# Will this change to a Trainium2 kernel pass its check?

The kernel runs 3 model parts in a row (llama1b, internvit, internlm) on the 8 cores of one Trainium2 chip. It is written with Tile and Bass and kept as a source tree under src/, which a build step joins into one file. The check builds it, runs it in the instruction-level simulator with the race detector on, and compares the outputs with a reference. The source before the change passes.

## The change

~~~diff
--- a/src/common/consts.py
+++ b/src/common/consts.py
@@ -6,8 +6,9 @@
     nc, a, pool = e.nc, e.arena, e.pool
     one, low, dig = a.x1[:, 0:128], a.x1[:, 128:256], a.x1[:, 256:384].rearrange("p (i b) -> p i b", b=8)
     nc.gpsimd.memset(one, 1.0)
-    pool.wait(pool.mark(nc.gpsimd.memset(low, 0.0)))
-    e.at["queued"] = pool.mark(diagonal(nc, dig, one.rearrange("p (i b) -> p i b", b=8), [[-1, 16], [-16, 8]]))
+    e.at["queued"] = pool.mark(nc.gpsimd.memset(low, 0.0))
+    pool.wait(e.at["queued"])
+    diagonal(nc, dig, one.rearrange("p (i b) -> p i b", b=8), [[-1, 16], [-16, 8]])
     pool.wait(pool.mark(diagonal(nc, one, one, [[-1, 128]])))
     e.at["ident"] = pool.mark(nc.gpsimd.tensor_copy(out=a.ident[:], in_=one))
     e.at["eps"] = pool.mark(nc.gpsimd.memset(a.eps[:], 1e-6))
@@ -16,10 +17,12 @@
     e.at["mask"] = pool.mark(nc.gpsimd.tensor_copy(out=a.mask[:], in_=low))
     for place, value in ((a.z, 0.0), (a.v[:, :, :, 64:65], 1.0), (a.vecrows, 0.0)):
         nc.gpsimd.memset(place[:], value)
-    pool.mark(nc.gpsimd.memset(a.pick[:], 0.0))
+    e.at["fills"] = pool.mark(nc.gpsimd.memset(a.pick[:], 0.0))
+def pads(e):
+    nc, a, pool = e.nc, e.arena, e.pool
     pool.settle()
     for place, value in ((a.kT[64:128], 0.0), (a.kT[64:65], 1.0), (a.qT[64:128], 0.0)):
-        e.at["pads"] = e.at["fills"] = pool.mark(nc.gpsimd.memset(place, value))
+        e.at["pads"] = pool.mark(nc.gpsimd.memset(place, value))
         pool.settle()
 def bias_rows(e):
     nc, a, pool = e.nc, e.arena, e.pool
--- a/src/common/warm.py
+++ b/src/common/warm.py
@@ -7,6 +7,7 @@
     b.free = e.pe.mark(ins)
 def keep(e, n):
     a, b = e.arena, e.banks.next(e.pe)
+    e.pe.wait(e.at["fills"])
     for _ in range(4 * n):
         ins = e.nc.tensor.matmul(out=b.f[:, 0:208], lhsT=a.ident[:], rhs=a.pick[:], start=True, stop=True)
     b.free = e.pe.mark(ins)
--- a/src/orders.py
+++ b/src/orders.py
@@ -1,5 +1,5 @@
 ATTENTION1 = """
-    N0 F0 y0 P0 f0 z0 F1 k0 R0 f1 Q1 h0 H0 F2 R1 f2 S0 h1 Q2 D0 H1 R2 M0 S1 D1 T0 Q3 h2 H2 M1 V0 R3 S2 X0 D2 T1 W0 h3 M2 V1 H3 X1 T2
+    F0 N0 w3 y0 P0 f0 z0 F1 k0 R0 f1 Q1 h0 H0 F2 R1 f2 S0 h1 Q2 D0 H1 R2 M0 S1 D1 T0 Q3 h2 H2 M1 V0 R3 S2 X0 D2 T1 W0 h3 M2 V1 H3 X1 T2
     Q4 R4 V2 W1 X2 h4 S3 H4 D3 W2 S4 D4 q5 M3 k5 R5 T3 h5 A0 H5 V3 C0 M4 E0 X3 T4 B0 S5 J5 V4 K5 W3 X4 M5 W4 T5 g0 V5 u0 X5 p0 g1 W5
     u1 p1"""
 HIDDEN = "G2 A1 C1 E1 G3 g4 B1 u4 p4 G5 G6 G7 I0 I1 I2 I3 I4 I5 I6 I7"
--- a/src/steps.py
+++ b/src/steps.py
@@ -32,7 +32,9 @@
     e.stream.want(*held[:n])
     del held[:n]
 def after_early(e, step, pid, held):
-    if step == "k0":
+    if step == "N0":
+        consts.pads(e)
+    elif step == "k0":
         consts.picker(e)
     elif step == "F2":
         rotary.load(e, 3, 6)
~~~

## Review

The diff splits a function pads off in consts.py, moves the queued mark, adds a fills wait in keep, and puts F0 before N0 plus a new w3. From the hunk in src/steps.py: what do the step letters N, F, w and after_early do?

~~~text
$ cat -n src/steps.py | sed -n '1,80p'
1	from src.common import consts, rank0, vectors, warm
2	from src.internlm import down as lm_down
3	from src.internlm import front as lm_front
4	from src.internlm import tail as lm_tail
5	from src.internlm import up as lm_up
6	from src.internvit import attention as iv_attention
7	from src.internvit import down as iv_down
8	from src.internvit import fold as iv_fold
9	from src.internvit import front as iv_front
10	from src.internvit import middle as iv_middle
11	from src.internvit import project as iv_project
12	from src.internvit import tail as iv_tail
13	from src.internvit import up as iv_up
14	from src.llama import attention, early, front, hidden, middle, rotary, tail
15	EARLY = {
16	    "N": early.norm, "P": early.spread, "F": front.columns, "f": front.factors, "Q": front.project, "q": front.queries, "y": front.queries_first, "z": front.queries_last, "k": front.keys_values, "R": rotary.products,
17	    "h": rotary.sums, "H": rotary.heads, "S": attention.scores, "D": attention.maxima, "J": attention.maxima_first, "K": attention.maxima_last,
18	    "M": attention.max_rows, "T": attention.weights, "V": attention.values, "X": attention.columns, "W": attention.output,
19	    "A": middle.residual, "C": middle.factors, "E": middle.scale, "B": middle.spread, "G": lambda e, j: hidden.run(e, 0, j), "I": lambda e, j: hidden.run(e, 1, j),
20	    "g": lambda e, j: hidden.gate(e, 0, j), "u": lambda e, j: hidden.up(e, 0, j), "p": lambda e, j: hidden.multiply(e, 0, j), "w": warm.keep,
21	}
22	LATE = {
23	    "L": tail.left, "a": tail.sum_left, "n": iv_front.norm, "p": iv_front.spread, "R": lambda e, i: (tail.right(e, 2 * i), tail.right(e, 2 * i + 1)), "r": tail.right, "Y": tail.sum_right,
24	    "Q": iv_project.run, "v": iv_project.value_rows, "S": iv_attention.scores, "D": iv_attention.maxima, "M": iv_attention.max_rows,
25	    "T": iv_attention.weights, "V": iv_attention.values, "X": iv_attention.columns, "W": iv_attention.output,
26	    "N": iv_middle.norm, "P": iv_middle.spread, "U": iv_up.run, "G": iv_down.run, "Z": iv_tail.run,
27	    "b": rank0.part, "w": warm.keep, "y": lm_front.norm, "z": lm_front.spread, "K": lm_up.run, "J": lm_down.run, "O": lm_tail.run,
28	}
29	EXP, LN_EXP, GELU = "exp_and_others", "natural_log_exp_and_others", "gelu_apprx_tanh_and_others"
30	def more(e, held, n, mark):
31	    e.sp.wait(mark)
32	    e.stream.want(*held[:n])
33	    del held[:n]
34	def after_early(e, step, pid, held):
35	    if step == "k0":
36	        consts.picker(e)
37	    elif step == "F2":
38	        rotary.load(e, 3, 6)
39	        vectors.load_biases(e)
40	        vectors.load_gains(e, [n for n in vectors.GAINS if n != "llama1b_g_a"], e.nc.sync)
41	        more(e, held, 2, e.at["hE", "got"])
42	    elif step == "Q2":
43	        consts.bias_rows(e)
44	    elif step == "W0":
45	        vectors.turn_biases(e)
46	    elif step == "W2":
47	        for half in range(2):
48	            middle.load(e, pid, half)
49	    elif step == "A0":
50	        more(e, held, 1, e.at["o2", "got"])
51	    elif step == "B0":
52	        more(e, held, 2, e.at["h0", "got"])
53	    elif step == "B1":
54	        more(e, held, len(held), e.at["h1", "got"])
55	    elif step == "u1":
56	        more(e, held, 4, e.at["o5", "got"])
57	    elif step == "W5":
58	        through = [lane.last() for lane in (e.pe, e.act, e.dve, e.pool)]
59	        e.stream.join(12, *through)
60	        e.stream.join(13, *through)
61	    elif step == "I0":
62	        tail.clear(e)
63	        iv_fold.run(e, 0, [e.at["columns", 1]])
64	    elif step == "I4":
65	        iv_fold.run(e, 1, [e.at["fold", 0]])
66	    elif step == "I7":
67	        e.at["hTB free"] = e.pe.last()
68	        e.nc.scalar.preload_act_table_set(LN_EXP)
69	SENDS = {
70	    "L2": lambda e: tail.send_left(e, 0), "L4": lambda e: tail.send_left(e, 1), "L5": lambda e: tail.send_left(e, 2),
71	    "b0": lambda e: tail.send_right(e, 0, 2), "r7": lambda e: tail.send_right(e, 2, 4), "P0": lambda e: tail.send_right(e, 4, 5),
72	    "W0": lambda e: iv_attention.send(e, 0, 1), "W2": lambda e: iv_attention.send(e, 1, 3), "W4": lambda e: iv_attention.send(e, 3, 5),
73	    "G0": lambda e: (iv_down.send(e, 0, 1), tail.send_right(e, 5, 7)), "G2": lambda e: iv_down.send(e, 1, 3), "G4": lambda e: iv_down.send(e, 3, 5),
74	}
75	TABLES = {"N1": GELU}
76	def after_late(e, step):
77	    halves = {"R": f"r{2 * int(step[1:]) + 1}"}.get(step[0], step)
78	    if halves in SENDS:
79	        SENDS[halves](e)
80	    if step in TABLES:
~~~

Steps maps N to early.norm, F to front.columns and w to warm.keep; after_early would call pads after N0. The call of consts.fill was not in these lines. Further in src/steps.py: where is the early loop, and how are step names parsed?

~~~text
$ cat -n src/steps.py | sed -n '80,150p'
80	    if step in TABLES:
81	        e.nc.scalar.preload_act_table_set(TABLES[step])
82	    if step == "r10":
83	        e.exchange.credit("part2 free", [e.arena.h3Tb[:]], [e.at[o, "sent"] for o in ("o20", "o21", "o23")])
84	    if step == "L2":
85	        iv_front.ones(e)
86	        iv_fold.biases(e)
87	    elif step == "p1":
88	        for q in range(2):
89	            e.stream.release(("w_down", q), e.at["down"], e.at["h21", "got"])
90	    elif step == "Q1":
91	        e.stream.release("w2_qkv", e.at["qkv2", 1])
92	    elif step == "r13":
93	        e.exchange.credit("hid free", [t[:] for t in (e.arena.h4T, e.arena.recv4a, e.arena.recv4b, e.arena.y4)], [e.at["down"]])
94	    elif step == "G0":
95	        e.stream.join(14, e.at["y0 right", 0], e.at["y0 right", 1], e.at["m0", "got"])
96	    elif step == "G4":
97	        e.stream.release("w2_up", e.at["m3", "got"])
98	    elif step == "b2":
99	        lm_down.residual(e)
100	def run_early(e, order, pid, held):
101	    for step in order.split():
102	        EARLY[step[0]](e, int(step[1]))
103	        after_early(e, step, pid, held)
104	def run_late(e, order):
105	    for step in order.split():
106	        LATE[step[0]](e, int(step[1:]))
107	        after_late(e, step)
~~~

The diff changes the marks queued, fills and pads and the functions of consts. Over the whole of src/, for them and for ident, eps and mask: who waits on each mark, and who calls warm and consts?

~~~text
$ grep -rnE '"(queued|fills|pads|ident|eps|mask)"|consts\.|warm\.|after_early|def keep|settle\(|ATTENTION1' src
src/llama/tail.py:23:        e.pool.settle()
src/llama/tail.py:25:    e.pool.settle()
src/llama/front.py:24:        pe.wait(loaded, e.at["ident"])
src/llama/attention.py:6:    softmax.scores(e, C, t, [e.at["heads", t], e.at["mask"], e.at["pads"]])
src/llama/middle.py:41:    pool.settle()
src/internvit/front.py:16:    pool.settle()
src/internvit/front.py:19:        pool.settle()
src/internvit/fold.py:19:    pool.settle()
src/internvit/fold.py:21:    pool.settle()
src/internvit/fold.py:23:    pool.settle()
src/schedule.py:15:    warm.start(e, 12)
src/schedule.py:17:    consts.fill(e)
src/schedule.py:18:    e.sp.wait(e.at["queued"])
src/schedule.py:33:            steps.run_early(e, orders.ATTENTION1 + " " + orders.HIDDEN, pid, held)
src/common/norm.py:4:    act.wait(ready, e.at["eps"])
src/common/warm.py:8:def keep(e, n):
src/common/sections.py:28:                lane.settle()
src/common/lanes.py:11:    def settle(self):
src/common/consts.py:10:    e.at["queued"] = pool.mark(diagonal(nc, dig, one.rearrange("p (i b) -> p i b", b=8), [[-1, 16], [-16, 8]]))
src/common/consts.py:12:    e.at["ident"] = pool.mark(nc.gpsimd.tensor_copy(out=a.ident[:], in_=one))
src/common/consts.py:13:    e.at["eps"] = pool.mark(nc.gpsimd.memset(a.eps[:], 1e-6))
src/common/consts.py:16:    e.at["mask"] = pool.mark(nc.gpsimd.tensor_copy(out=a.mask[:], in_=low))
src/common/consts.py:20:    pool.settle()
src/common/consts.py:22:        e.at["pads"] = e.at["fills"] = pool.mark(nc.gpsimd.memset(place, value))
src/common/consts.py:23:        pool.settle()
src/common/consts.py:33:    pool.settle()
src/common/consts.py:37:    dve.wait(e.at["pads"])
src/common/vectors.py:25:    e.sp.wait(e.at["fills"])
src/common/places.py:9:    "ident": (TOP, [128, 128], BF),
src/common/places.py:10:    "mask": (TOP + 256, [128, 128], BF),
src/common/places.py:16:    "eps": (TOP + 2560, [128, 1], F32),
src/steps.py:20:    "g": lambda e, j: hidden.gate(e, 0, j), "u": lambda e, j: hidden.up(e, 0, j), "p": lambda e, j: hidden.multiply(e, 0, j), "w": warm.keep,
src/steps.py:27:    "b": rank0.part, "w": warm.keep, "y": lm_front.norm, "z": lm_front.spread, "K": lm_up.run, "J": lm_down.run, "O": lm_tail.run,
src/steps.py:34:def after_early(e, step, pid, held):
src/steps.py:36:        consts.picker(e)
src/steps.py:43:        consts.bias_rows(e)
src/steps.py:103:        after_early(e, step, pid, held)
src/orders.py:1:ATTENTION1 = """
~~~

run_early calls each step and then after_early. Grep shows queued waited on in src/schedule.py line 18, fills in src/common/vectors.py line 25, pads in llama/attention.py line 6 and consts.py line 37. Following those, what does src/schedule.py issue before and after line 18?

~~~text
$ cat -n src/schedule.py | sed -n '1,60p'
1	from concourse import mybir
2	from src import orders, steps
3	from src.common import consts, rank0, vectors, warm
4	from src.common.env import Env
5	from src.common.names import BF
6	from src.common.sections import section
7	from src.internlm import plan as lm_plan
8	from src.internvit import plan as iv_plan
9	from src.llama import early, plan, rotary
10	def start(e):
11	    loads = [*plan.loads(e.ins), *iv_plan.loads(e.ins), *lm_plan.loads(e.ins)]
12	    e.stream.want(loads[0])
13	    vectors.load_gains(e, ["llama1b_g_a"], e.nc.scalar)
14	    early.load(e)
15	    warm.start(e, 12)
16	    e.nc.scalar.preload_act_table_set(steps.EXP)
17	    consts.fill(e)
18	    e.sp.wait(e.at["queued"])
19	    e.stream.want(*loads[1 : plan.FIRST])
20	    rotary.load(e, 0, 3)
21	    return loads[plan.FIRST :]
22	def in_flight(*parts):
23	    return [way + part for way in ("got_", "sent_") for part in parts]
24	def run(tc, ins, outs):
25	    e = Env(tc, ins, outs)
26	    nc = tc.nc
27	    e.y = rank0.buffers(nc, BF)
28	    queues = {mybir.EngineType.SP, mybir.EngineType.Activation}
29	    with tc.manual_schedule(engines=queues):
30	        with section(e, "main", ["load29", "load30", "load31"]):
31	            held = start(e)
32	            pid = nc.sync.partition_id()
33	            steps.run_early(e, orders.ATTENTION1 + " " + orders.HIDDEN, pid, held)
34	            steps.run_late(e, orders.HAND_OVER)
35	            steps.run_late(e, orders.LAYER2)
36	        rank0.store(e, nc.sync, pid, "y0", (1, 6))
37	        with section(e, "layer2", ["load33", *in_flight("y1a", "y1b")]):
38	            steps.run_late(e, orders.LAYER2B)
39	        rank0.store(e, nc.sync, pid, "y0", (0, 6), rank0.RIGHT)
40	        rank0.store(e, nc.sync, pid, "y0", (0, 1))
41	        rank0.store(e, nc.sync, pid, "y1a")
42	        rank0.store(e, nc.sync, pid, "y1b")
43	        with section(e, "layer3", in_flight("y2a", "y2b")):
44	            e.dve.mark(nc.vector.memset(e.arena.small2[:, 60:61], 0.0))
45	            steps.run_late(e, orders.LAYER3)
46	        for side in range(2):
47	            rank0.store_side(e, nc.sync, pid, side)
~~~

src/schedule.py issues stream loads and rotary.load behind the queued wait on sp at line 18, and steps run after consts.fill. The call of the fills reader was not in these lines. From the hunks in src/common/consts.py: which tiles does fill write in which order, and what do picker and bias_rows do on pool and dve?

~~~text
$ cat -n src/common/consts.py | sed -n '1,60p'
1	from src.common.names import AXIS, OP
2	MASKED = -float(2**30)
3	def diagonal(nc, out, in_, pattern, fill=0.0, op=OP.is_equal, base=0):
4	    return nc.gpsimd.affine_select(out=out, in_=in_, pattern=pattern, compare_op=op, fill=fill, base=base, channel_multiplier=1)
5	def fill(e):
6	    nc, a, pool = e.nc, e.arena, e.pool
7	    one, low, dig = a.x1[:, 0:128], a.x1[:, 128:256], a.x1[:, 256:384].rearrange("p (i b) -> p i b", b=8)
8	    nc.gpsimd.memset(one, 1.0)
9	    pool.wait(pool.mark(nc.gpsimd.memset(low, 0.0)))
10	    e.at["queued"] = pool.mark(diagonal(nc, dig, one.rearrange("p (i b) -> p i b", b=8), [[-1, 16], [-16, 8]]))
11	    pool.wait(pool.mark(diagonal(nc, one, one, [[-1, 128]])))
12	    e.at["ident"] = pool.mark(nc.gpsimd.tensor_copy(out=a.ident[:], in_=one))
13	    e.at["eps"] = pool.mark(nc.gpsimd.memset(a.eps[:], 1e-6))
14	    e.at["half"] = pool.mark(nc.gpsimd.memset(a.half[:], -0.5))
15	    pool.wait(pool.mark(diagonal(nc, low, low, [[-1, 128]], MASKED, OP.is_ge)))
16	    e.at["mask"] = pool.mark(nc.gpsimd.tensor_copy(out=a.mask[:], in_=low))
17	    for place, value in ((a.z, 0.0), (a.v[:, :, :, 64:65], 1.0), (a.vecrows, 0.0)):
18	        nc.gpsimd.memset(place[:], value)
19	    pool.mark(nc.gpsimd.memset(a.pick[:], 0.0))
20	    pool.settle()
21	    for place, value in ((a.kT[64:128], 0.0), (a.kT[64:65], 1.0), (a.qT[64:128], 0.0)):
22	        e.at["pads"] = e.at["fills"] = pool.mark(nc.gpsimd.memset(place, value))
23	        pool.settle()
24	def bias_rows(e):
25	    nc, a, pool = e.nc, e.arena, e.pool
26	    one = a.x1[:, 400:432]
27	    pool.wait(pool.mark(nc.gpsimd.memset(one, 1.0)))
28	    pool.wait(pool.mark(diagonal(nc, a.bias49[:], one, [[0, 32]], base=-49)))
29	    pool.wait(pool.mark(diagonal(nc, one, one, [[0, 32]], base=-48)))
30	    groups = lambda x: x.rearrange("p (g n) -> p g n", g=4)
31	    ident, ones = groups(a.x1[:, 0:128]), one.unsqueeze(1).broadcast_to([128, 4, 32])
32	    e.at["bias rows"] = pool.mark(nc.gpsimd.tensor_tensor(out=groups(a.biased[:]), in0=ident, in1=ones, op=OP.add))
33	    pool.settle()
34	def picker(e):
35	    nc, a, dve = e.nc, e.arena, e.dve
36	    dig, ones = a.x1[:, 256:384].rearrange("p (i b) -> p i b", b=8), a.x1[:, 384:400]
37	    dve.wait(e.at["pads"])
38	    dve.wait(dve.mark(nc.vector.tensor_reduce(out=ones, in_=dig, axis=AXIS.X, op=OP.add)))
39	    e.at["pick"] = dve.mark(nc.vector.tensor_copy(out=a.pick[:, 96:112], in_=ones))
~~~

In consts.fill, pick is zeroed before the pads; picker writes pick columns 96 to 112 on dve after waiting for pads and for its own reduce. Hazards: keep's read of pick against picker's write, the dig write losing its mark, banks taken in a new order by F0 and w3, and queued firing earlier. What does lanes.py define about mark, wait and settle?

~~~text
$ grep -rnE . src/common/lanes.py
1:from src.common.names import AF, OP
2:class Lane:
3:    def __init__(self, tc, eng, name):
4:        self.eng, self.name, self.sem, self.count, self.seen = eng, name, tc.alloc_semaphore(name), 0, {}
5:    def mark(self, ins):
6:        ins.then_inc(self.sem, 1)
7:        self.count += 1
8:        return self.sem, self.count
9:    def last(self):
10:        return self.sem, self.count
11:    def settle(self):
12:        self.wait(self.last())
13:    def wait(self, *marks):
14:        for m in marks:
15:            if m is not None and self.seen.get(m[0].num, 0) < m[1]:
16:                self.eng.wait_ge(*m)
17:                self.seen[m[0].num] = m[1]
18:    def copy(self, out, in_, scale=None):
19:        act = self.name == "act"
20:        if scale is None:
21:            return (self.eng.copy if act else self.eng.tensor_copy)(out=out, in_=in_)
22:        if act:
23:            return self.eng.activation(out=out, in_=in_, func=AF.Copy, scale=scale)
24:        return self.eng.tensor_scalar(out=out, in0=in_, scalar1=scale, scalar2=None, op0=OP.mult)
25:class Gate:
26:    def __init__(self, tc, name, tensors):
27:        self.name, self.sem, self.count, self.tensors = name, tc.alloc_semaphore(name), 0, tensors
28:    def raise_by(self, n):
29:        self.count += n
30:        return self.sem, self.count
~~~

lanes.py shows mark increments one counter per engine and wait skips counts already seen; settle waits on the last mark. keep and banks were not in those lines. Next, over src/common: what does warm.keep take from banks?

~~~text
$ grep -rnE 'banks|\bfree\b|def next|def start|def keep|range\(|"(pick|x1|z|vecrows|v|kT|qT|small|bias49|biased|cos|rows)"|TOP ?=|a\.pick|a\.ident|want|matmul' src/common
src/common/mix.py:1:from src.common.matmul import share
src/common/mix.py:4:def values(e, c, t, ready=(), free=()):
src/common/mix.py:7:    b = e.banks.next(pe)
src/common/mix.py:9:    for h in range(c.heads):
src/common/mix.py:10:        for r in range(n):
src/common/mix.py:11:            ins = nc.tensor.matmul(out=b.f[:, 65 * h : 65 * h + 65], lhsT=p[:, t % 2, r, h, :], rhs=v[:, r, h % v.shape[2], :], start=r == 0, stop=r == n - 1)
src/common/mix.py:13:    o = b.f[:, 0 : 65 * c.heads].rearrange("p (h n) -> p h n", h=c.heads)
src/common/mix.py:17:    dve.wait(dve.mark(nc.vector.reciprocal(out=inv, in_=o[:, :, 64:65])), e.at.get((c.tag + "mixT", t - 2)), *free)
src/common/mix.py:18:    halves, heads = (lambda x: x.rearrange("p (e j) n -> p e j n", e=2)), getattr(a, c.mix)[:, t % 2].rearrange("p (j e) n -> p e j n", e=2)
src/common/mix.py:19:    b.free = e.at[c.tag + "mix", t] = dve.mark(nc.vector.tensor_tensor(out=heads, in0=halves(o[:, :, 0:64]), in1=halves(inv).broadcast_to([128, 2, c.heads // 2, 64]), op=OP.mult))
src/common/mix.py:22:    b = e.banks.next(e.pe)
src/common/mix.py:25:    e.at[c.tag + "mixT", t] = turn(e, b, [mix[:, t % 2, 2 * j : 2 * j + 2, :] for j in range(n)])
src/common/mix.py:27:    b.free = e.at[c.tag + "mixed", t] = dve.mark(dve.copy(mixT[:, t % 2], b.b[:, 0 : 128 * n].rearrange("p (j n) -> p j n", j=n)))
src/common/mix.py:28:def output(e, c, t, wo, part, ready=(), free=()):
src/common/mix.py:33:        pairs = [(mixT[:, t % 2, j, :], wo[:, j, cols]) for j in range(c.heads // 2)]
src/common/mix.py:34:        e.at[c.tag + "part", t, "pe"], e.at[c.tag + "part", t, q] = share(e, pairs, part[:, cols], e.act if lane == "a" else e.dve, free)
src/common/turn.py:7:        ins = e.nc.tensor.transpose(out=at, in_=piece, identity=e.arena.ident[lo : lo + n, lo : lo + n])
src/common/turn.py:10:    block = src[:, 0 : 128 * blocks].rearrange("p (f k) -> p k f", k=blocks)
src/common/turn.py:12:    for k0 in range(0, blocks, 8):
src/common/turn.py:13:        b = e.banks.next(e.pe)
src/common/turn.py:14:        b.free = evacuate(b, k0, turn(e, b, [block[rows, k0 + k, :] for k in range(8)]))
src/common/turn.py:15:    return b.free
src/common/norm.py:14:def layer_norm(e, halves, rw, cuts, free):
src/common/norm.py:16:    st, mv = a.small2[rw, 0:12].rearrange("p (a n) -> p a n", n=6), a.small2[rw, 12:14]
src/common/norm.py:23:    dve.wait(m, *free)
src/common/norm.py:25:    act.wait(m, *free)
src/common/norm.py:33:def over_rms(e, x, out, rs, rw, cut, ready, free=()):
src/common/norm.py:37:        act.wait(ready, *free)
src/common/norm.py:41:    dve.wait(ready, *free)
src/common/rank0.py:3:ENGINES = {rank: 16 if rank < 4 else 8 for rank in range(8)}
src/common/rank0.py:8:    ("y0a", "y0", [(1, 3, LEFT), (3, 6, LEFT)], [("y0", half) for half in range(2)]),
src/common/rank0.py:55:    rows = e.y[buffer][:, :, :, :].rearrange("t c r n -> (t c r) n")
src/common/warm.py:1:def start(e, n):
src/common/warm.py:4:    b = e.banks.next(e.pe)
src/common/warm.py:5:    for _ in range(n):
src/common/warm.py:6:        ins = e.nc.tensor.matmul(out=b.f[:], lhsT=a.blank[:, 0:128], rhs=a.blank[:], start=True, stop=True)
src/common/warm.py:7:    b.free = e.pe.mark(ins)
src/common/warm.py:8:def keep(e, n):
src/common/warm.py:9:    a, b = e.arena, e.banks.next(e.pe)
src/common/warm.py:10:    for _ in range(4 * n):
(130 lines in all)
~~~

In warm.py keep takes banks.next and issues 4n matmuls; its operands in the diff are ident and pick, and e.pe marks afterwards. Placements were cut off and stay open, as does who calls the fills reader. The moved step F0 and steps f, k use src/llama/front.py: what does pe wait for in columns?

~~~text
$ cat -n src/llama/front.py | sed -n '1,80p'
1	from src.common import vectors
2	from src.common.stream import view
3	from src.common.names import AF
4	from src.common.norm import inv_rms
5	from src.common.turn import scaled, turn
6	from src.llama import early
7	from src.llama.config import DIRECT, TILES, WIDTH
8	def factors(e, t):
9	    nc, a, act = e.nc, e.arena, e.act
10	    x, ss = e.stream.tensor(("x", t))[:, 0:WIDTH], a.small[:, t : t + 1]
11	    act.wait(e.stream.mark["x", t])
12	    e.at["squared", t] = act.mark(nc.scalar.activation(out=a.junk[:], in_=x, func=AF.Square, scale=WIDTH**-0.5, accum_out=ss))
13	    e.at["rs", t] = inv_rms(e, a.small[:, 8 + t : 9 + t], ss, e.at["squared", t])
14	    release(e, t)
15	def release(e, t):
16	    if ("squared", t) in e.at and ("x turned", t) in e.at:
17	        e.stream.release(("x", t), e.at["x turned", t], e.at["squared", t])
18	def columns(e, t):
19	    a, pe, dve = e.arena, e.pe, e.dve
20	    x, loaded = e.stream.tensor(("x", t))[:, 0:WIDTH], e.stream.mark["x", t]
21	    block, g = x.rearrange("p (f k) -> p k f", k=16), vectors.gain(e, "llama1b_g_a")
22	    for h in range(2):
23	        b = e.banks.next(pe)
24	        pe.wait(loaded, e.at["ident"])
25	        turned = turn(e, b, [block[:, 8 * h + k, :] for k in range(8)])
26	        dve.wait(turned, e.at["llama1b_g_a"], e.at.get(("qkv", t - 2)))
27	        out, ks = a.xT[:, t % 2, 8 * h : 8 * h + 8, :], slice(8 * h, 8 * h + 8)
28	        b.free, e.at["xT", t, h] = scaled(e, out, b.b[:].rearrange("p (k n) -> p k n", n=128), g[:, ks])
29	    e.at["x turned", t] = turned
30	    release(e, t)
31	def project(e, t):
32	    queries(e, t)
33	    keys_values(e, t)
34	def tokens(e, t, k):
35	    if t < DIRECT:
36	        return e.arena.xT[:, t % 2, k, :], e.at["xT", t, k // 8]
37	    return early.turned(e, t, k), e.at["hE", "got"]
38	def queries(e, t, part=slice(0, 16)):
39	    pe, wq = e.pe, view(e.stream.tensor("w_q"), [16, 256])
40	    if part.start == 0:
41	        e.at["q", t] = e.banks.next(pe)
42	    for k in range(16)[part]:
43	        x, ready = tokens(e, t, k)
44	        pe.wait(ready, e.stream.mark["w_q", k // 8])
45	        e.nc.tensor.matmul(out=e.at["q", t].f[:, 0:256], lhsT=x, rhs=wq[:, k, :], start=k == 0, stop=k == 15)
46	def queries_first(e, t):
47	    queries(e, t, slice(0, 8))
48	def queries_last(e, t):
49	    queries(e, t, slice(8, 16))
50	def keys_values(e, t):
51	    nc, a, pe, act = e.nc, e.arena, e.pe, e.act
52	    b, wkv = e.at["q", t], view(e.stream.tensor("w_kv"), [2, 16, 64])
53	    pe.wait(e.stream.mark["w_kv"])
54	    for k in range(16):
55	        ins = nc.tensor.matmul(out=b.f[:, 256:384], lhsT=tokens(e, t, k)[0], rhs=wkv[:, :, k, :], start=k == 0, stop=k == 15)
56	    e.at["qkv", t] = pe.mark(ins)
57	    if t == TILES - 1:
58	        e.stream.release("w_q", e.at["qkv", t])
59	        e.stream.release("w_kv", e.at["qkv", t])
60	        for slot in (10, 11):
61	            e.stream.join(slot, e.at["qkv", t])
62	    act.wait(e.at["qkv", t], e.at.get(("rs", t)), e.at.get(("turned", t - 2)))
63	    rs = a.small[:, 8 + t : 9 + t] if t < DIRECT else 1.0
64	    e.at["qk", t] = act.mark(nc.scalar.activation(out=a.qk[:, t % 2], in_=b.f[:, 0:320], func=AF.Copy, scale=rs))
65	    b.free = e.at["v", t] = act.mark(nc.scalar.activation(out=a.v[:, t, 0, 0:64], in_=b.f[:, 320:384], func=AF.Copy, scale=rs))
~~~

In front.py lines 22 to 28, columns makes dve wait on the value returned by turn, and F1 stands between w3 and k0 in the new order; turn's return is to be confirmed. The pads now follow step N0, which is in the module early per src/steps.py line 16. What do norm, spread and load in src/llama/early.py do on pool, banks and sp?

~~~text
$ cat -n src/llama/early.py | sed -n '1,80p'
1	from src.common import vectors
2	from src.common.names import AF, CORES, OP
3	from src.common.norm import inv_rms, over_rms
4	from src.common.turn import columns
5	from src.llama.config import DIRECT, WIDTH
6	ROWS = slice(0, 48)
7	def load(e):
8	    g, a = e.nc.gpsimd, e.arena
9	    gate = e.gate("early", [a.xE])
10	    for arm in g.switch_core_id(n=512):
11	        first = 128 * DIRECT + 48 * (arm.logical % CORES)
12	        g.dma_start(out=a.xE[ROWS, :], in_=e.ins["llama1b_x"][first : first + 48, :]).then_inc(gate.sem, 16)
13	    e.at["early"] = gate.raise_by(16)
14	def norm(e, _=0):
15	    nc, a, act = e.nc, e.arena, e.act
16	    ss, rs = a.small[ROWS, 46:47], a.small[ROWS, 47:48]
17	    act.wait(e.at["early"])
18	    squared = act.mark(nc.scalar.activation(out=a.xnE[ROWS, :], in_=a.xE[ROWS, :], func=AF.Square, scale=WIDTH**-0.5, accum_out=ss))
19	    e.at["normedE"] = over_rms(e, a.xE, a.xnE, rs, ROWS, 0, inv_rms(e, rs, ss, squared, ROWS))
20	def spread(e, _=0):
21	    nc, a, dve, g = e.nc, e.arena, e.dve, vectors.gain(e, "llama1b_g_a")
22	    dve.wait(e.at["llama1b_g_a"])
23	    def evacuate(b, k0, turned):
24	        dve.wait(turned)
25	        src = b.b[:].rearrange("p (k j) -> p j k", k=8)[:, ROWS, :]
26	        gain = g[:, k0 : k0 + 8].unsqueeze(1).broadcast_to([128, 48, 8])
27	        return dve.mark(nc.vector.tensor_tensor(out=a.hsE[:, :, k0 : k0 + 8], in0=src, in1=gain, op=OP.mult))
28	    last = columns(e, a.xnE, ROWS, 16, e.at["normedE"], evacuate)
29	    e.exchange.send("hE", a.hE[:], a.hsE[:].rearrange("p j k -> p (j k)"), [a.hE, a.hsE], [last], repeat="R p f -> S p R f")
30	def turned(e, t, k):
31	    first = 128 * (t - DIRECT)
32	    return e.arena.hE[:].rearrange("p r (j k) -> p (r j) k", k=16)[:, first : first + 128, k]
~~~

early.norm works on act and calls inv_rms and over_rms, with no pool code printed in norm, and spread sends hE by exchange. Still open from the names in consts.py and warm.py: how is a bank picked and held, who touches z, pick, vecrows, ident and x1, where are they placed, what does turn return, and who calls load_biases?

~~~text
$ grep -rnE 'class Bank|banks ?=|self\.free|self\.(at|turn|i|n|k)\b.*%|wait\(b\.free|\.free\)|a\.(z|x1|pick|vecrows)\b|arena\.(z|x1|pick|kT|qT)\b|"(pick|x1|z|vecrows|kT|qT|v|blank|hE|xnE|hsE)":|return .*mark\(ins\)' src
src/llama/tail.py:36:        b.free = dve.mark(nc.vector.tensor_tensor(out=out[:, :, c, :], in0=pairs(b.f[rw, :]), in1=pairs(rows.half_of(a.x1, half)[rw, p]), op=OP.add))
src/llama/middle.py:21:    recv, x1, sq = a.recvB if half else a.recvA, rows.half_of(a.x1, half), a.small[:, 40:44]
src/llama/middle.py:33:        act.wait(b.free)
src/llama/middle.py:47:    e.at["normed1", half] = over_rms(e, rows.half_of(a.x1, half), a.xn, a.small[:, 45:46], slice(0, 128), 1024, e.at["rs1", half], [e.at.get(("columns", half - 1))])
src/internvit/middle.py:7:    a, rw, banks = e.arena, ROWS[i], [e.banks.next(e.pe) for _ in range(2)]
src/internlm/down.py:12:        w, banks = view(e.stream.tensor(("w3", "down", q)), [8, 512]), [e.banks.next(e.pe) for _ in places]
src/internlm/down.py:28:            marks.append(b.free)
src/internlm/tail.py:13:    other.wait(b.free)
src/common/turn.py:8:    return e.pe.mark(ins)
src/common/warm.py:11:        ins = e.nc.tensor.matmul(out=b.f[:, 0:208], lhsT=a.ident[:], rhs=a.pick[:], start=True, stop=True)
src/common/banks.py:2:class Bank:
src/common/banks.py:4:        self.f, self.b, self.free = ap, ap.bitcast(BF), None
src/common/banks.py:5:class Banks:
src/common/banks.py:10:        b = self.ring[self.n % 8]
src/common/banks.py:11:        assert b.free != "held", f"bank {self.n % 8} is taken again before its reader is known"
src/common/banks.py:17:        if self.n % 8 + n > 8:
src/common/banks.py:18:            self.n += -self.n % 8
src/common/banks.py:19:        at = self.n % 8
src/common/stream.py:5:        self.queue, self.free, self.slot_of, self.mark, self.n = [], [(s, ()) for s in range(now)], {}, {}, 0
src/common/stream.py:12:        while self.queue and self.free:
src/common/stream.py:14:            s, marks = self.free.pop(0)
src/common/stream.py:32:        self.free.append((self.slot_of[key], marks))
src/common/stream.py:35:        self.free.append((slot, marks))
src/common/rows.py:15:            mine.setdefault(r // 32, []).append((a.pick[:, 96 - r % 32 : 128 - r % 32], src, marks))
src/common/consts.py:7:    one, low, dig = a.x1[:, 0:128], a.x1[:, 128:256], a.x1[:, 256:384].rearrange("p (i b) -> p i b", b=8)
src/common/consts.py:17:    for place, value in ((a.z, 0.0), (a.v[:, :, :, 64:65], 1.0), (a.vecrows, 0.0)):
src/common/consts.py:19:    pool.mark(nc.gpsimd.memset(a.pick[:], 0.0))
src/common/consts.py:26:    one = a.x1[:, 400:432]
src/common/consts.py:31:    ident, ones = groups(a.x1[:, 0:128]), one.unsqueeze(1).broadcast_to([128, 4, 32])
src/common/consts.py:36:    dig, ones = a.x1[:, 256:384].rearrange("p (i b) -> p i b", b=8), a.x1[:, 384:400]
src/common/consts.py:39:    e.at["pick"] = dve.mark(nc.vector.tensor_copy(out=a.pick[:, 96:112], in_=ones))
src/common/vectors.py:24:    rows = e.arena.vecrows
src/common/vectors.py:33:    e.dve.wait(e.pe.mark(e.nc.tensor.transpose(out=b.b[:, 0:128], in_=a.vecrows[:], identity=a.ident[:])))
src/common/env.py:16:        self.banks = Banks(nc)
src/common/places.py:8:    "hE": (SLOT * NOW, [128, 8, 768], BF),
src/common/places.py:11:    "pick": (TOP + 512, [128, 208], BF),
src/common/places.py:14:    "z": (TOP + 1312, [128, 2, 4, 65], BF),
src/common/places.py:21:    "x1": (TOP + 2592, [128, 2048], F32),
src/common/places.py:30:    "vecrows": (TOP + 18976, [128, 128], BF),
src/common/places.py:36:    "blank": (TOP + 22048, [128, 512], BF),
(50 lines in all)
~~~

banks.py uses a ring of 8 with a held assertion and a group function that skips to a boundary; places.py puts hE at slots, pick at TOP + 512 and x1 at TOP + 2592. turn.py line 8 returns a pe mark. The transpose that reads vecrows is in vectors.py line 33; load_biases is called in steps.py line 39. How exactly do next and the grouping treat a ring shifted by the bank of w3?

~~~text
$ cat -n src/common/banks.py | sed -n '1,40p'
1	from src.common.names import BF, F32
2	class Bank:
3	    def __init__(self, ap):
4	        self.f, self.b, self.free = ap, ap.bitcast(BF), None
5	class Banks:
6	    def __init__(self, nc):
7	        self.tensor = nc.alloc_psum_tensor("banks", [128, 8, 512], F32)
8	        self.ring, self.n = [Bank(self.tensor[:, i, :]) for i in range(8)], 0
9	    def next(self, lane):
10	        b = self.ring[self.n % 8]
11	        assert b.free != "held", f"bank {self.n % 8} is taken again before its reader is known"
12	        self.n += 1
13	        lane.wait(*(b.free if isinstance(b.free, list) else [b.free]))
14	        b.free = "held"
15	        return b
16	    def row(self, n):
17	        if self.n % 8 + n > 8:
18	            self.n += -self.n % 8
19	        at = self.n % 8
20	        return self.tensor[:, at : at + n, :].rearrange("p b n -> p (b n)")
~~~

Lines 9 to 20 of banks.py show that next refuses a held bank and that row skips to bank 0 if its banks would not fit before bank 8; w3 takes one bank more, which shifts the steps after it by one until a skip of row can change that. In softmax.py, which functions take how many banks, where does row follow, and when do they release the held banks?

~~~text
$ grep -rnE '^def |banks\.|^ +(for|while|if) |share\(|b\.free|\.free = |columns\(e|^C = |TILES|DIRECT|PAIRED' src/common/softmax.py
2:def scores(e, c, t, ready):
6:    flat, banks, marks = e.banks.row(-(-c.heads * n // 512)), [], []
8:    for h in range(c.heads):
10:        while at < end:
11:            if at % 512 == 0:
12:                banks.append(e.banks.next(pe))
16:            if masked:
19:            if at % 512 == 0 or at == c.heads * n:
23:    for h in range(0, c.heads, per):
27:def maxima(e, c, t, free=(), part=slice(None)):
31:    for src, hs, banks, m in e.at[c.tag + "scores", t][part]:
34:        for b in banks:
35:            b.free = dve.last()
36:def max_rows(e, c, t):
38:    b = e.banks.next(pe)
40:    for h in range(c.heads):
45:    b.free = e.at[c.tag + "row", t] = act.mark(nc.scalar.copy(out=row, in_=b.b[64:65, 0 : 128 * c.heads].rearrange("p (h n) -> p h n", h=c.heads)))
46:def weights(e, c, t, free=()):
52:    for r0 in range(0, n, per):
53:        b, rs = e.banks.next(pe), range(r0, min(r0 + per, n))
54:        for i, r in enumerate(rs):
56:            if k.shape[1] == 1:
58:                if c.causal and r == t:
61:                for h in range(c.heads):
67:        b.free = e.at[c.tag + "exp", t] = act.mark(nc.scalar.activation(out=p[:, t % 2, rs.start : rs.stop], in_=src, func=AF.Exp, scale=0.125))
~~~

softmax.py line 6 asks row for as many banks as scores needs, line 12 takes each with next, and maxima frees them at lines 34 to 35; the scores are held from S to D, and J and K divide that. Whole bank counts for the rotary steps were not shown and stay open, as does the placement of xT and xE.

## Verdict

1. The change marks queued before dig, ends fills at pick, puts pads after N0, moves F0 ahead and adds w3. 2. Main risk: picker (consts.py 39) writes pick on dve while w3 reads it on pe. pads does not order these. F1 lies between w3 and k0: its turn marks pe after w3 (turn.py 8), and dve waits for it (front.py 26) before picker. 3. w3 reads ident and the zeroed pick; its new wait on fills follows both on pool. Formerly early steps had no w. 4. dig lost its mark, but picker waits for pads, a later pool mark; pads is set after N0, before k0. 5. queued now lets sp issue loads before dig; x1 is at TOP + 2592, and the slots of those loads likely lie elsewhere. This is open and weighed low. 6. pads stays ahead of attention.py 6. fills still follows vecrows for vectors.py 25. 7. w3 takes one more bank of the ring. next waits for a free mark issued earlier; the q bank is held from y0 to k0 over likely four others, fewer than 8. Rotary and score holds with the skips of row were not fully counted: open, likely harmless. 8. F0 before N0: xT against xE placement is unread, open; likely disjoint. Outcome: the hazards that were worked through are ordered.

Forecast: passes.

## The check

~~~text
tile_stack_llama1b_internvit_internlm.py: 51 modules, 1582 lines
Relative error of output 0 in the simulator: 4.124e-03
Relative error of output 1 in the simulator: 5.474e-03
Relative error of output 2 in the simulator: 6.625e-03
1 passed
~~~

## What the pass rests on

The check passed with all three outputs within relative error 6.625e-03, so the open placement and bank questions did not make it fail. The most direct new dependency is the fills wait in keep, ahead of matmuls that read pick. Does w3 lose its order behind the pool memset of pick when that wait alone is removed?

The pe wait on fills in warm.keep orders the reads of pick by the w3 matmuls after the pool memset of pick in consts.fill. The earlier F0 step makes pe wait only for its load and ident, and ident is marked on pool before the pick memset. Without the fills wait nothing that was read orders the memset before w3, so the race detector should report a conflict on pick between pool's write and pe's read.

~~~diff
--- a/src/common/warm.py
+++ b/src/common/warm.py
@@ -7,7 +7,6 @@
     b.free = e.pe.mark(ins)
 def keep(e, n):
     a, b = e.arena, e.banks.next(e.pe)
-    e.pe.wait(e.at["fills"])
     for _ in range(4 * n):
         ins = e.nc.tensor.matmul(out=b.f[:, 0:208], lhsT=a.ident[:], rhs=a.pick[:], start=True, stop=True)
     b.free = e.pe.mark(ins)
~~~

The check should then fail with a data race: likely a RaceCondition between the Pool memset that zeroes pick in consts.fill and a PE matmul of warm.keep at step w3.

~~~text
tile_stack_llama1b_internvit_internlm.py: 51 modules, 1581 lines
E   concourse.bass_interp.WorkerRaceCondition: Worker process crashed during simulation: 1 (exit code 1), 2 (exit code 1), 3 (exit code 1), 4 (exit code 1), 5 (exit code 1), 6 (exit code 1), 7 (exit code 1), 8 (exit code 1)
E   Worker 1 raised bass_rust.RaceCondition: Single-core race (core 0)
E   READ(timed_kernel/pick_112) without proper synchronization with prior op WRITE(timed_kernel/pick_112) which is Pool instruction #19, but this READ is only synchronized with Pool instructions through #11.
E   Prior Instruction I-1258 :  PL Memset out=[dt.bfloat16@timed_kernel/pick_112_set:[[208, 128], [1, 208]]] mode=Const constant=0  update:S[pool]++1 layer=timed_kernel
E   Current Instruction I-1308 :  PE Matmult out=[dt.float32@banks_set+1536:[[4096, 128], [1, 208]]] in=[dt.bfloat16@timed_kernel/pick_112_set:[[208, 128], [1, 208]], dt.bfloat16@timed_kernel/ident_110_set:[[128, 128], [1, 128]]] start_tensor_calc=True stop_tensor_calc=True tile_size=(128, 128) tile_position=(0, 0)  layer=timed_kernel
E   Prior WRITE AP: PhysicalAccessPattern(ap=[[208, 128], [1, 208]], offset=0, dtype=dt.bfloat16, dynamic_ap_info=None, memref='timed_kernel/pick_112', memsetref='timed_kernel/pick_112_set', shape_register=None, bass_ap=None)
E   Current READ AP: PhysicalAccessPattern(ap=[[208, 128], [1, 208]], offset=0, dtype=dt.bfloat16, dynamic_ap_info=None, memref='timed_kernel/pick_112', memsetref='timed_kernel/pick_112_set', shape_register=None, bass_ap=None)
E   Shadow view of prior WRITE:45
E   Shadow view of current READ:45
E   Prior Instruction Traceback:
E     File "test_sim_stack_llama1b_internvit_internlm.py", line 1161, in test_tile_stack_llama1b_internvit_internlm
E       _rtest()
E     File "test_sim_stack_llama1b_internvit_internlm.py", line 867, in test_tile_stack_llama1b_internvit_internlm
E       _ret = tile_stack_llama1b_internvit_internlm_kernel(tc, ins, outs)
E     File "src/main.py:6, in tile_stack_llama1b_internvit_internlm_kernel
E       schedule__run(tc, ins, outs)
E     File "src/schedule.py:31, in schedule__run
E       held = schedule__start(e)
E     File "src/schedule.py:17, in schedule__start
E       common_consts__fill(e)
E     File "src/common/consts.py:20, in common_consts__fill
E       e.at["fills"] = pool.mark(nc.gpsimd.memset(a.pick[:], 0.0))
E   Current Instruction Traceback:
E     File "test_sim_stack_llama1b_internvit_internlm.py", line 1161, in test_tile_stack_llama1b_internvit_internlm
E       _rtest()
E     File "test_sim_stack_llama1b_internvit_internlm.py", line 867, in test_tile_stack_llama1b_internvit_internlm
E       _ret = tile_stack_llama1b_internvit_internlm_kernel(tc, ins, outs)
E     File "src/main.py:6, in tile_stack_llama1b_internvit_internlm_kernel
E       schedule__run(tc, ins, outs)
E     File "src/schedule.py:33, in schedule__run
E       steps__run_early(e, orders__ATTENTION1 + " " + orders__HIDDEN, pid, held)
E     File "src/steps.py:104, in steps__run_early
E       steps__EARLY[step[0]](e, int(step[1]))
E     File "src/common/warm.py:11, in common_warm__keep
E       ins = e.nc.tensor.matmul(out=b.f[:, 0:208], lhsT=a.ident[:], rhs=a.pick[:], start=True, stop=True)
E   caused by RuntimeError: in instruction I-1308: OpDebugInfo(OpDebugInfoData { op_name: None, tensorizer_id: None, filename: Some("tile_stack_llama1b_internvit_internlm.py"), lineno: Some(506), bass_funcname: Some("common_warm__keep"), kernel_name: Some("test_tile_stack_llama1b_internvit_internlm:timed_kernel"), 
E   (The other workers' errors are in this exception's `raised`, and on stderr.)
1 failed
~~~

## Why

In src/common/warm.py, keep waits on pe for the mark fills, which the changed src/common/consts.py sets on the pool memset that zeroes pick, so the matmuls of w3 read pick after that write. The changed kernel passed; with that wait alone removed, worker 1 raised RaceCondition: the PE read of pick was synchronized with Pool instructions through #11 only, while the memset is #19. The runs do not isolate the later write of pick by picker, the earlier queued mark, the moved pads or the order of F0 and N0. In these runs, the kernel with the fills wait ahead of keep's reads passed, the changed order without it raced, and the source before the change passed without that wait, its ATTENTION1 naming no w step.

Read before the verdict: src/steps.py:1-80, src/steps.py:80-150, src/schedule.py:1-60, src/common/consts.py:1-60, src/llama/front.py:1-80, src/llama/early.py:1-80, src/common/banks.py:1-40.
